# Will this change to a Trainium2 kernel pass its check?

The kernel runs 3 model parts in a row (retnet, t5enc, opt) on the 8 cores of one Trainium2 chip. It is written with Tile and Bass and kept as a source tree under src/, which a build step joins into one file. The check builds it, runs it in the instruction-level simulator with the race detector on, and compares the outputs with a reference. The source before the change passes.

## The change

~~~diff
--- a/src/common/output.py
+++ b/src/common/output.py
@@ -1,7 +1,6 @@
 from concourse import mybir
 from concourse.replica_groups import get_cc_xor_peer_info
-from src.common.costs import EVACUATE
-from src.common.dims import CORES, FS, J, P
+from src.common.dims import CORES, D, FS, J, P
 from src.common.env import BF
 from src.common.evac import copy
 from src.common.transpose import transpose_blocks
@@ -12,36 +11,41 @@
         way = lambda r, arm=arm: get_cc_xor_peer_info(arm.logical - arm.logical % CORES + r, r, node_id_4=arm.node_id_4)
         yield rank, way
 class Results:
-    def __init__(self, env):
-        self.env = env
-    def send(self, index, chunk, rows):
+    def __init__(self, env, fast):
+        self.env, self.fast = env, fast
+    def place(self, index, block):
+        exchange = self.env.exchange
+        if index not in self.fast:
+            return exchange.met[index][block.start : block.stop, :]
+        first, n = block.start % P, block.start // P
+        return exchange.features[1][first : first + block.size, n * D : (n + 1) * D]
+    def send(self, index, chunk, pieces):
         cc, slot = self.env.exchange.cc, self.env.exchange.slots[f"o{index}{chunk.index}"]
-        met = self.env.exchange.met[index]
         for rank, way in arms(self.env):
             to = way(rank)
-            for i, b in enumerate(chunk.blocks):
+            for block, rows in pieces:
                 cc.remote_dma(
-                    met[b.start : b.stop, rank * FS : (rank + 1) * FS], rows(i), remote_sem=slot,
+                    self.place(index, block)[:, rank * FS : (rank + 1) * FS], rows, remote_sem=slot,
                     pid=to.peer_pid, routing_id=to.peer_routing_id, dma_engine_mask=to.peer_dma_mask,
                 )
-    def store(self, index, chunk):
-        env, cc = self.env, self.env.exchange.cc
-        rows = env.exchange.met[index][chunk.start : chunk.stop, :]
+    def store(self, index, chunk, blocks):
+        env, cc, out = self.env, self.env.exchange.cc, self.env.outs[index]
         for rank, way in arms(env):
             if rank == 0:
-                inc = len(chunk.blocks) * sum(way(r).peer_dma_mask.bit_count() for r in range(CORES))
-                cc.wait_inc(env.exchange.slots[f"o{index}{chunk.index}"], inc, acquire=[rows])
-                env.nc.gpsimd.dma_start(out=env.outs[index][chunk.start : chunk.stop, :], in_=rows)
+                inc = len(blocks) * sum(way(r).peer_dma_mask.bit_count() for r in range(CORES))
+                places = [self.place(index, b) for b in blocks]
+                cc.wait_inc(env.exchange.slots[f"o{index}{chunk.index}"], inc, acquire=places)
+                for b, place in zip(blocks, places):
+                    env.nc.gpsimd.dma_start(out=out[b.start : b.stop, :], in_=place)
 def deliver(env, mine, chunk, index, wait):
     env.before_send(60)
-    tiles = []
-    for b in chunk.blocks:
-        tiles.append(env.tile(f"rows_out_{chunk.index}", [P, FS], BF))
-        turned = transpose_blocks(env, "small", [mine[:, j, b.here] for j in range(J)])
-        copy(env, tiles[-1][0 : b.size, :].rearrange("p (j q) -> p j q", q=P), turned)
-        yield 0
-    env.results.send(index, chunk, lambda i: tiles[i][0 : chunk.blocks[i].size, :])
+    blocks = chunk.parts
+    rows = env.tile(f"rows_out_{chunk.index}", [P, len(blocks), FS], BF)
+    for i, b in enumerate(blocks):
+        turned = transpose_blocks(env, "wide", [mine[:, j, b.here] for j in range(J)])
+        copy(env, rows[0 : b.size, i, :].rearrange("p (j q) -> p j q", q=P), turned)
+    yield 0
+    env.results.send(index, chunk, [(b, rows[0 : b.size, i, :]) for i, b in enumerate(blocks)])
     yield wait
-    env.results.store(index, chunk)
-    yield EVACUATE
+    env.results.store(index, chunk, blocks)
 
--- a/src/layout.py
+++ b/src/layout.py
@@ -6,6 +6,7 @@
 from src.t5enc import plan as t5enc
 from src.t5enc.config import EPS as T5_EPS
 LIMIT = 212_800
+FAST = (2,)
 EPSILONS = sorted({RET_EPS, RET_EPS_HEAD, T5_EPS, OPT_EPS})
 _COMMON = [
     ("zeros", 512, 1),
@@ -40,8 +41,8 @@
     ("send_0", 768, 2),
     ("send_1", 768, 2),
     ("send_2", 384, 2),
-    ("rows_out_0", 512, 3),
-    ("rows_out_1", 512, 3),
+    ("rows_out_0", 1536, 1),
+    ("rows_out_1", 1536, 1),
     ("out_0", 1536, 1),
     ("out_1", 1536, 1),
     ("res_0", 3072, 1),
--- a/src/main.py
+++ b/src/main.py
@@ -37,6 +37,6 @@
         env.stream = WeightStream(env, env.arena.pool, layout.LIMIT)
         layout.add_loads(env.stream, ins, lambda: env.t5_done)
         env.vectors = Vectors(env, layout.vectors(ins))
-        env.exchange, env.results = Exchange(env, ctx), Results(env)
+        env.exchange, env.results = Exchange(env, ctx), Results(env, layout.FAST)
         schedule.run(env)
 
--- a/src/opt/layer.py
+++ b/src/opt/layer.py
@@ -60,5 +60,5 @@
             yield from residual.add(env, stream.place, arrivals, stream.x, after, f"opt{i}.b_down")
             if not last:
                 yield from stream.update_mean()
-        yield from output.deliver(env, after, c, 2, 5_000)
+        yield from output.deliver(env, after, c, 2, 4_000)
 
--- a/src/retnet/inputs.py
+++ b/src/retnet/inputs.py
@@ -38,7 +38,7 @@
     out = env.tile(f"res_{chunk.index}", [P, J, chunk.size], F32)
     for i, b in enumerate(chunk.blocks):
         rows = own[:, i, :]
-        turned = transpose_blocks(env, "small", [rows[:, j * P : (j + 1) * P] for j in range(J)])
+        turned = transpose_blocks(env, "wide", [rows[:, j * P : (j + 1) * P] for j in range(J)])
         copy(env, out[:, :, b.here], turned)
     return out
 
--- a/src/retnet/retention.py
+++ b/src/retnet/retention.py
@@ -40,7 +40,7 @@
     yield 3 * EVACUATE
     for i, b in enumerate(blocks):
         gated = norm.gated(i)
-        turned = transpose_blocks(env, "small", [gated[:, e * P : (e + 1) * P] for e in range(config.KV_TILES)])
+        turned = transpose_blocks(env, "wide", [gated[:, e * P : (e + 1) * P] for e in range(config.KV_TILES)])
         copy(env, out[:, :, b.here], turned)
         yield 0
     yield EVACUATE
~~~

## Review

The change moves the delivery of output 2 from exchange.met into exchange.features[1] and moves transposes from the small to the wide banks. Where in src/ are features, met, slots and parts defined and used?

~~~text
$ grep -rnE 'features|\bmet\b|slots|\.parts|parts\b' src
src/retnet/layer.py:41:            self.res[c] = inputs.own_features(env, c, own[c])
src/retnet/inputs.py:37:def own_features(env, chunk, own):
src/common/output.py:18:        cc, slot = self.env.exchange.cc, self.env.exchange.slots[f"o{index}{chunk.index}"]
src/common/output.py:19:        met = self.env.exchange.met[index]
src/common/output.py:24:                    met[b.start : b.stop, rank * FS : (rank + 1) * FS], rows(i), remote_sem=slot,
src/common/output.py:29:        rows = env.exchange.met[index][chunk.start : chunk.stop, :]
src/common/output.py:33:                cc.wait_inc(env.exchange.slots[f"o{index}{chunk.index}"], inc, acquire=[rows])
src/common/dims.py:33:    def parts(self):
src/common/project.py:12:    env.in_partial, parts, arrivals = True, [], []
src/common/project.py:22:        parts.append(out)
src/common/project.py:26:        sums(parts)
src/common/project.py:30:    parts = env.exchange.part_view(place, j)
src/common/project.py:33:    accumulate(env, out, [(env.consts.ident[:], parts[:, r, :]) for r in range(CORES)])
src/common/exchange.py:16:        self.features = [tile(f"h_{c}", [P, KT * ROW]) for c in range(CHUNKS)]
src/common/exchange.py:17:        self.parts = [tile(f"met_{c}", [P, J, CORES, TOKENS]) for c in range(CHUNKS)]
src/common/exchange.py:20:        self.met = [env.nc.dram_tensor(f"met_{i}", list(out.shape), BF) for i, out in enumerate(env.outs)]
src/common/exchange.py:21:        every = [t[:] for t in (*self.features, *self.parts, *self.rows.values())] + [t[:, :] for t in self.met]
src/common/exchange.py:25:        self.slots = dict(zip(names, self.cc.sems))
src/common/exchange.py:27:        inc = self.cc.remote_dma_broadcast_einops(dst, src, remote_sem=self.slots[slot], **pattern)
src/common/exchange.py:30:        self.cc.wait_inc(self.slots[slot], inc, acquire=[dst])
src/common/exchange.py:33:        return place.cut(self.features[place.buffer][:], KT, place.pad)
src/common/exchange.py:35:        tile = self.parts[place.buffer][:, j, :, :]
src/layout.py:54:_parts, _end = stack(_at, *_PARTS)
src/layout.py:60:for _areas in (_parts, _early, _second, *(areas for areas, _ in _layers)):
src/opt/norm.py:26:        def send(parts):
src/opt/norm.py:28:            tiles = [parts[j][:, r, :] for j in range(J) for r in range(CORES)]
src/opt/qkv.py:26:    for b in chunk.parts:
~~~

The first grep showed parts defined in src/common/dims.py at line 33. What are the block sizes and starts in chunk.blocks and chunk.parts, and the values of P, FS, D and KT?

~~~text
$ cat -n src/common/dims.py | sed -n '1,70p'
1	from dataclasses import dataclass
2	P = 128
3	CORES = 8
4	D = 2048
5	KT = D // P
6	FS = D // CORES
7	J = FS // P
8	BANK = 2048
9	EVERY = ("core_a", "core_b", "hbm")
10	@dataclass(frozen=True)
11	class Block:
12	    start: int
13	    size: int
14	    at: int
15	    @property
16	    def here(self):
17	        return slice(self.at, self.at + self.size)
18	    @property
19	    def stop(self):
20	        return self.start + self.size
21	@dataclass(frozen=True)
22	class Chunk:
23	    index: int
24	    start: int
25	    size: int
26	    @property
27	    def stop(self):
28	        return self.start + self.size
29	    @property
30	    def blocks(self):
31	        return [Block(self.start + at, min(P, self.size - at), at) for at in range(0, self.size, P)]
32	    @property
33	    def parts(self):
34	        cuts = [self.start, *range(self.start // P * P + P, self.stop, P), self.stop]
35	        return [Block(a, b - a, a - self.start) for a, b in zip(cuts, cuts[1:])]
36	def chunks(tokens, size):
37	    return [Chunk(i, i * size, size) for i in range(tokens // size)]
~~~

The first grep did not show the memory sizes themselves, only that src/layout.py stacks areas near line 54. At which offsets do the rows_out tiles, the feature buffers and their neighbours lie?

~~~text
$ cat -n src/layout.py | sed -n '1,80p'
1	from src.common.arena import stack
2	from src.opt import plan as opt
3	from src.opt.config import EPS as OPT_EPS
4	from src.retnet import plan as retnet
5	from src.retnet.config import EPS as RET_EPS, EPS_HEAD as RET_EPS_HEAD
6	from src.t5enc import plan as t5enc
7	from src.t5enc.config import EPS as T5_EPS
8	LIMIT = 212_800
9	EPSILONS = sorted({RET_EPS, RET_EPS_HEAD, T5_EPS, OPT_EPS})
10	_COMMON = [
11	    ("zeros", 512, 1),
12	    ("ones", 256, 1),
13	    ("ones32", 512, 1),
14	    ("ident", 256, 1),
15	    ("ident32", 512, 1),
16	    ("flip", 256, 1),
17	    ("flip32", 512, 1),
18	    ("vector_rows", 256, 2),
19	    ("vectors_0", 96, 1),
20	    ("vectors_1", 256, 1),
21	    ("vectors_2", 256, 1),
22	    ("exact_0", 64, 1),
23	    ("exact_1", 128, 1),
24	    ("exact_2", 128, 1),
25	    ("eps", 32, 2),
26	    ("dev_rows_0", 768, 1),
27	    ("dev_rows_2", 768, 1),
28	    ("stat_rows_0", 1536, 1),
29	    ("stat_rows_1", 1536, 1),
30	    ("stat_rows_2", 1536, 1),
31	    ("stat_row", 1536, 2),
32	    ("square_0", 1536, 1),
33	    ("square_1", 1536, 1),
34	    ("column_0", 32, 1),
35	    ("column_1", 32, 1),
36	    ("top", 32, 16),
37	    ("diag", 512, 2),
38	    ("scale_0", 1536, 1),
39	    ("scale_1", 1536, 1),
40	    ("send_0", 768, 2),
41	    ("send_1", 768, 2),
42	    ("send_2", 384, 2),
43	    ("rows_out_0", 512, 3),
44	    ("rows_out_1", 512, 3),
45	    ("out_0", 1536, 1),
46	    ("out_1", 1536, 1),
47	    ("res_0", 3072, 1),
48	    ("res_1", 3072, 1),
49	    ("h_0", 12416, 1),
50	    ("met_0", 12288, 1),
51	]
52	_PARTS = [("part_0", 6144, 1), ("part_1", 6144, 1)]
53	SBUF, _at = stack(0, *_COMMON)
54	_parts, _end = stack(_at, *_PARTS)
55	_early, _early_end = stack(_at, *retnet.EARLY)
56	assert _early_end <= _end
57	_layers = [stack(_end, *areas) for areas in (retnet.AREAS, t5enc.AREAS, opt.AREAS)]
58	assert _layers[2][1] <= stack(_end, *t5enc.BEFORE_OPT)[1]
59	_second, LOW = stack(max(end for _, end in _layers), ("h_1", 12416, 1), ("met_1", 12288, 1))
60	for _areas in (_parts, _early, _second, *(areas for areas, _ in _layers)):
61	    SBUF |= _areas
62	LOW_LATE = _layers[2][1]
63	BANKS = {
64	    "lin": (0, 1, 2),
65	    "wide": (2, 1, 4),
66	    "ret_scores": (2, 1, 2),
67	    "ret_mix": (4, 1, 2),
68	    "t5_scores": (2, 2, 2),
69	    "t5_turn": (6, 1, 2),
70	    "opt_scores": (2, 1, 3),
71	    "opt_turn": (5, 1, 2),
72	    "small": (7, 1, 1),
73	}
74	def add_loads(stream, ins, t5_done):
75	    loads = opt.loads(ins)
76	    stream.add(retnet.loads(ins) + t5enc.loads(ins) + loads[: opt.EARLY], LOW)
77	    for load in loads[opt.EARLY :]:
78	        load.when = t5_done
79	    stream.add(loads[opt.EARLY :], LOW_LATE)
80	def vectors(ins):
~~~

Line 79 of src/layout.py loads late opt weights from LOW_LATE, the end of the opt areas, and line 59 places h_1 above all layer ends, so h_1 may share bytes with late weights. Open hazards: those shared bytes, slot counts, wide banks 2 to 5 against the other banks, Pool order. Which files handle the stream?

~~~text
$ grep -rnE 'WeightStream|LOW|t5_done|release|LIMIT|in_partial|before_send|expected|"wide"|"small"' src
src/main.py:8:from src.common.stream import WeightStream
src/main.py:37:        env.stream = WeightStream(env, env.arena.pool, layout.LIMIT)
src/main.py:38:        layout.add_loads(env.stream, ins, lambda: env.t5_done)
src/retnet/layer.py:24:        env.before_send(0)
src/retnet/layer.py:51:        env.before_send(56)
src/retnet/layer.py:56:        env.before_send(12)
src/retnet/layer.py:63:        env.before_send(19)
src/retnet/inputs.py:24:            turned = transpose_blocks(env, "wide", [rows[:, q * P : (q + 1) * P] for q in range(k, k + HALF)])
src/retnet/inputs.py:41:        turned = transpose_blocks(env, "small", [rows[:, j * P : (j + 1) * P] for j in range(J)])
src/retnet/tables.py:18:            turned = transpose_blocks(env, "wide", [rows[:, b.start // P, :] for b in c.blocks])
src/retnet/retention.py:43:        turned = transpose_blocks(env, "small", [gated[:, e * P : (e + 1) * P] for e in range(config.KV_TILES)])
src/retnet/qkvg.py:12:        banks.append(env.bank("wide"))
src/common/stats.py:6:    c, bank = env.consts, env.bank("small")
src/common/stats.py:13:    bank, row = env.bank("small"), env.tile("stat_row", [1, 1, chunk.size], F32)
src/common/stats.py:18:    bank = env.bank("small")
src/common/stats.py:43:            bank = env.bank("small")
src/common/output.py:36:    env.before_send(60)
src/common/output.py:40:        turned = transpose_blocks(env, "small", [mine[:, j, b.here] for j in range(J)])
src/common/stream.py:23:class WeightStream:
src/common/stream.py:55:        env.expected = sorted(t for t in env.expected if t > env.now - PACE)
src/common/stream.py:56:        for expected in env.expected:
src/common/stream.py:57:            if expected < time + PACE:
src/common/stream.py:58:                time = max(time, expected + PACE)
src/common/project.py:10:    if env.in_partial:
src/common/project.py:11:        yield lambda: not env.in_partial
src/common/project.py:12:    env.in_partial, parts, arrivals = True, [], []
src/common/project.py:17:            env, "wide", weight, moving, range(j, J * CORES, J), n,
src/common/project.py:27:    env.in_partial = False
src/common/project.py:31:    bank = env.bank("wide")
src/common/vectors.py:17:        turned = env.bank("small", [P, 1024], BF)
src/common/env.py:14:        self.turn, self.in_partial, self.t5_done = 0, False, False
src/common/env.py:18:        self.expected = []
src/common/env.py:34:    def before_send(self, microseconds):
src/common/exchange.py:38:        self.env.expected.append(time)
src/layout.py:8:LIMIT = 212_800
src/layout.py:59:_second, LOW = stack(max(end for _, end in _layers), ("h_1", 12416, 1), ("met_1", 12288, 1))
src/layout.py:62:LOW_LATE = _layers[2][1]
src/layout.py:65:    "wide": (2, 1, 4),
src/layout.py:72:    "small": (7, 1, 1),
src/layout.py:74:def add_loads(stream, ins, t5_done):
(50 lines in all)
~~~

The grep answered that weights are placed by src/common/stream.py from line 23, built in src/main.py line 37. How does the stream pick addresses between LOW or LOW_LATE and LIMIT, and when does it load?

~~~text
$ cat -n src/common/stream.py | sed -n '1,80p'
1	from dataclasses import dataclass
2	from math import prod
3	from typing import Any
4	from concourse import mybir
5	from src.common.costs import OVERDUE, PACE
6	from src.common.env import BF
7	USES = 2
8	MIB = 8192
9	SEMAPHORES = 8
10	@dataclass
11	class Load:
12	    name: str
13	    source: Any
14	    tile: Any = None
15	    at: int = 0
16	    size: int = 0
17	    uses: int = USES
18	    section: Any = None
19	    slow: int = 1
20	    when: Any = staticmethod(lambda: True)
21	    def __post_init__(self):
22	        self.size = 2 * prod(self.source.shape[1:])
23	class WeightStream:
24	    def __init__(self, env, pool, high):
25	        self.env, self.pool, self.high = env, pool, high
26	        self.low, self.lows = high, {}
27	        self.waiting, self.live, self.loads, self.asides = [], [], {}, []
28	        self.next = 0.0
29	        self.done_sems = [env.tc.alloc_semaphore(f"load_{i}") for i in range(SEMAPHORES)]
30	        self.begun = 0
31	    def add(self, loads, low):
32	        for load in loads:
33	            assert load.name not in self.loads, load.name
34	            self.loads[load.name] = load
35	            self.lows[load.name] = low
36	            self.waiting.append(load)
37	    def find(self, load):
38	        low, size = self.lows[load.name], load.size
39	        if not self.live:
40	            return low
41	        head, tail = self.live[0].at, self.live[-1].at + self.live[-1].size
42	        if tail > head:
43	            if tail + size <= self.high:
44	                return tail
45	            return low if low + size <= head else None
46	        return tail if tail + size <= head else None
47	    def start(self, most=None):
48	        while most != 0 and self.issue():
49	            most = most and most - 1
50	    def pace(self):
51	        return self.env.now >= self.next_time() and self.begin_next()
52	    def next_time(self):
53	        env = self.env
54	        time = max(self.next, env.fabric, env.now)
55	        env.expected = sorted(t for t in env.expected if t > env.now - PACE)
56	        for expected in env.expected:
57	            if expected < time + PACE:
58	                time = max(time, expected + PACE)
59	        return min(time, max(self.next + OVERDUE, env.now))
60	    def begin_next(self):
61	        env = self.env
62	        if not (load := self.issue()):
63	            return False
64	        self.next = env.now + PACE * load.slow * load.size / MIB
65	        dep = mybir.DependencyInfo(mybir.DependencyClass.Sync, mybir.DependencyReason.DATA)
66	        env.tc.add_manual_dep(load.section, env.last.ins.name, dep, reason="pace of the loads")
67	        return True
68	    def hurry(self):
69	        return self.begin_next()
70	    def aside(self, load, place, when):
71	        self.asides.append((load, place, when))
72	    def issue(self):
73	        if not self.waiting or not self.waiting[0].when() or (at := self.find(self.waiting[0])) is None:
74	            return self.issue_aside()
75	        load = self.waiting.pop(0)
76	        load.at = at
77	        self.live.append(load)
78	        load.tile = self.pool.tile(list(load.source.shape), BF, name=load.name.replace(".", "_"), offset=at)
79	        return self.begin(load)
80	    def issue_aside(self):
~~~

Loads are put at raw offsets in a shared pool as a ring from their low bound to the high bound, at lines 37 to 46 and 78 of src/common/stream.py. The lines seen so far do not show the sizes and order of the opt areas and loads. What do the plans of opt say about AREAS, EARLY and loads?

~~~text
$ grep -rnE . src/opt/plan.py
1:from src.common.arena import Shared
2:from src.common.weights import by_columns, by_rows, rows
3:from src.opt import config
4:def _line(c):
5:    return [
6:        (f"opt_q_{c}", 768, 1),
7:        (f"opt_mixT_{c}", 768, 1),
8:        (f"opt_hid_{c}", 3072, 1),
9:        (f"opt_mean_{c}", 768, 1),
10:        (f"opt_centred_{c}", 1536, 1),
11:        (f"opt_out_{c}", 768, 1),
12:        (f"opt_res_{c}", 1536, 1),
13:    ]
14:AREAS = [
15:    *_line(0),
16:    *_line(1),
17:    ("opt_k", 1536, 2),
18:    ("opt_val", 1536, 2),
19:    ("opt_exp", 768, 4),
20:    ("opt_turned", 2304, 2),
21:    ("opt_mask", 512, 1),
22:    Shared([("opt_pre", 768, 3)], [("opt_mask32", 1024, 1)]),
23:    ("opt_folded", 32, 3),
24:]
25:UP_PIECES = [256] * 4
26:EARLY = 4
27:def loads(ins):
28:    out = []
29:    for i in range(config.LAYERS):
30:        w = {k.removeprefix("opt_w_"): v[i] for k, v in ins.items() if k.startswith("opt_w_")}
31:        for name in ("q", "k", "v"):
32:            out += by_columns(f"opt{i}.{name}", w[name], [256])
33:        out += by_rows(f"opt{i}.o", w["o"], 2)
34:        out += by_columns(f"opt{i}.up", w["up"], UP_PIECES)
35:        out += by_rows(f"opt{i}.down", w["down"], 2)
36:    return out
37:def vectors(ins):
38:    layers = range(config.LAYERS)
39:    group = lambda *names: [([f"opt{i}.{n}" for i in layers], rows(ins[f"opt_{n}"], "l (k p) -> (l k) p")) for n in names]
40:    return group("g_a", "b_q", "b_k", "b_v", "b_o", "g_m", "b_up", "b_down"), group("b_a", "b_m")
~~~

From src/layout.py lines 11 to 52, _COMMON sums to 62112 and the two part areas lift it to 74400; the opt areas add 35168, so LOW_LATE is 109568. Of the areas of the three model parts, the lines seen so far give those of opt only. Which areas does the t5enc plan list, and which end before opt?

~~~text
$ grep -rnE . src/t5enc/plan.py
1:from src.common.weights import by_columns, by_rows, rows
2:def _line(c):
3:    return [(f"t5_q_{c}", 1536, 1), (f"t5_k_{c}", 1536, 1), (f"t5_val_{c}", 1536, 1), (f"t5_mixT_{c}", 1536, 1)]
4:BEFORE_OPT = [("t5_bias", 2816, 4), *_line(0), *_line(1), ("t5_exp", 1536, 3), ("t5_turned", 9216, 1)]
5:AREAS = [*BEFORE_OPT, ("t5_hid_0", 3840, 1), ("t5_hid_1", 3840, 1), ("t5_pre", 1536, 3)]
6:GATE_PIECES = [128] * 5
7:def loads(ins):
8:    w = {k.removeprefix("t5enc_w_"): v for k, v in ins.items() if k.startswith("t5enc_w_")}
9:    out = []
10:    for name in ("q", "k", "v"):
11:        out += by_columns(f"t5.{name}", w[name], [256])
12:    out += by_rows("t5.o", w["o"], 2)
13:    gate, up = by_columns("t5.gate", w["gate"], GATE_PIECES), by_columns("t5.up", w["up"], GATE_PIECES)
14:    for pair in zip(gate, up):
15:        out += pair
16:    return out + by_rows("t5.down", w["down"], 1)
17:def vectors(ins):
18:    return [(["t5.g_a"], rows(ins["t5enc_g_a"])), (["t5.g_m"], rows(ins["t5enc_g_m"]))]
~~~

The t5enc areas end at 124064, and h_1 starts no lower. The lines seen so far do not show the place where t5_done turns true. Which line sets it, who delivers outputs, and which Place calls use buffer 1?

~~~text
$ grep -rnE 't5_done =|Place\(|deliver\(|CHUNKS =|TOKENS =|LAYERS =|HIDDEN|chunks\(' src
src/retnet/config.py:2:TOKENS = 768
src/retnet/config.py:3:CHUNKS = chunks(TOKENS, 384)
src/retnet/config.py:6:HIDDEN = 4096 // 8
src/retnet/config.py:7:HIDDEN_TILES = HIDDEN // P
src/retnet/layer.py:21:        return Place(c, c.index, c.index)
src/retnet/layer.py:69:        yield from output.deliver(env, out, c, 0, 20_000)
src/retnet/mlp.py:11:    hidden = env.tile(f"ret_hid_{chunk.index}", [P, config.HIDDEN_TILES, n], BF)
src/retnet/mlp.py:18:    yield from tiles_by_feature(env, "lin", up, moving, range(config.HIDDEN_TILES), n, evacuate)
src/retnet/mlp.py:21:    moving = [hidden[:, m, :] for m in range(config.HIDDEN_TILES)]
src/common/output.py:35:def deliver(env, mine, chunk, index, wait):
src/common/dims.py:36:def chunks(tokens, size):
src/common/env.py:14:        self.turn, self.in_partial, self.t5_done = 0, False, False
src/common/exchange.py:7:TOKENS = 384
src/opt/config.py:2:TOKENS = 384
src/opt/config.py:3:CHUNKS = chunks(TOKENS, 192)
src/opt/config.py:4:LAYERS = 2
src/opt/config.py:6:HIDDEN = 8192 // 8
src/opt/config.py:7:HIDDEN_TILES = HIDDEN // P
src/opt/layer.py:45:        stream = norm.Stream(env, before, Place(c, 2 * c.index, 0, c.index, pad=2), c)
src/opt/layer.py:53:            h, scale = yield from self.norm(i, "m", config.HIDDEN_TILES, stream, c)
src/opt/layer.py:63:        yield from output.deliver(env, after, c, 2, 5_000)
src/opt/mlp.py:13:    hidden = env.tile(f"opt_hid_{chunk.index}", [P, config.HIDDEN_TILES, n], BF)
src/opt/mlp.py:21:    yield from tiles_by_feature(env, "lin", weight, moving, range(config.HIDDEN_TILES), width, evacuate)
src/opt/mlp.py:23:    moving = [hidden[:, m, :] for m in range(config.HIDDEN_TILES)]
src/t5enc/config.py:2:TOKENS = 768
src/t5enc/config.py:3:CHUNKS = chunks(TOKENS, 384)
src/t5enc/config.py:5:HIDDEN = 5120 // 8
src/t5enc/config.py:6:HIDDEN_TILES = HIDDEN // P
src/t5enc/layer.py:12:        env, place = self.env, Place(c, c.index, c.index)
src/t5enc/layer.py:29:        env.t5_done = self.left == 0
src/t5enc/layer.py:34:        yield from output.deliver(env, out, c, 1, 20_000)
src/t5enc/mlp.py:12:    hidden = env.tile(f"t5_hid_{chunk.index}", [P, config.HIDDEN_TILES, n], BF)
src/t5enc/mlp.py:13:    for m in range(config.HIDDEN_TILES):
src/t5enc/mlp.py:28:    return (yield from partial(env, "t5.down", [hidden[:, m, :] for m in range(config.HIDDEN_TILES)], 1, place, chunk))
~~~

t5_done is set at src/t5enc/layer.py line 29; the late opt loads wait for it, and the lower bound of their ring is 109568. What do docs/ say of overlapping tiles?

~~~text
$ grep -rnE 'shared_outs|overlap|acquire|offset' docs
(library or docs, not printed)
~~~

The lines seen so far do not show the retnet areas, which together with those of t5enc set the base of h_1. What is the exact list, and which pieces do the retnet loads have?

~~~text
$ cat -n src/retnet/plan.py | sed -n '1,40p'
1	from src.common.arena import Shared
2	from src.common.weights import by_columns, by_rows, rows
3	def _line(c, blocks):
4	    return [
5	        Shared(
6	            [(f"ret_angles_{c}", 768, 2), (f"ret_cos_{c}", 1536, 1), (f"ret_sin_{c}", 1536, 1)],
7	            [(f"ret_faded_{c}", blocks * 768, 1)],
8	            [(f"ret_mixT_{c}", 3072, 1)],
9	        ),
10	        (f"ret_q_{c}", 1536, 1),
11	        (f"ret_k_{c}", 1536, 1),
12	        (f"ret_val_{c}", 3072, 1),
13	        (f"ret_gate_{c}", 3072, 1),
14	        Shared([(f"ret_mix_{c}", 2048, 3)], [(f"ret_hid_{c}", 3072, 1)], [(f"ret_own_{c}", 1536, 1)]),
15	        (f"ret_cols_{c}", 32, 4),
16	    ]
17	AREAS = [
18	    *_line(0, 3),
19	    Shared(_line(1, 6), [("trig_rows", 1536, 2)]),
20	    ("ret_fade", 3072, 1),
21	    ("ret_gated", 1024, 2),
22	    ("ret_bn", 32, 4),
23	    Shared([("ret_turn", 1536, 3)], [("x_junk", 4096, 1)], [("fade_gap", 3072, 1)]),
24	]
25	EARLY = [("x_rows", 4096, 3)]
26	def loads(ins):
27	    w = {k.removeprefix("retnet_w_"): v for k, v in ins.items() if k.startswith("retnet_w_")}
28	    return (
29	        by_columns("ret.q", w["q"], [256])
30	        + by_columns("ret.k", w["k"], [256])
31	        + by_rows("ret.v", w["v"], 8)
32	        + by_rows("ret.g", w["g"], 8)
33	        + by_rows("ret.o", w["o"], 2)
34	        + by_rows("ret.up", w["up"], 8)
35	        + by_rows("ret.down", w["down"], 2)
36	    )
37	def vectors(ins):
38	    return [(["ret.g_a"], rows(ins["retnet_g_a"])), (["ret.g_m"], rows(ins["retnet_g_m"]))]
~~~

src/retnet/plan.py gives 124448 as the retnet end and so the base of h_1, which ends at 136864, above LOW_LATE 109568 and below LOW 149152. The docs grep pointed to docs/trainium-docs/programming-models/02-tile.md. What rules follow if an older overlapped tile is used after the newer one's write?

~~~text
$ cat -n docs/trainium-docs/programming-models/02-tile.md | sed -n '46,94p'
(library or docs, not printed)
~~~

Line 48 of 02-tile.md says that tiles placed with offset= may overlap, and that Tile holds back the first write of a tile until every tile that was written before it on the same bytes has been used for the last time. How many bytes does each piece from by_columns and by_rows in src/common/weights.py take?

~~~text
$ grep -rnE . src/common/weights.py
1:from src.common.dims import P
2:from src.common.stream import Load
3:def rows(vector, pattern="(k p) -> k p"):
4:    return vector.rearrange(pattern, p=P)
5:def by_rows(name, weight, per):
6:    view = weight.rearrange("(k p) c -> p k c", p=P)
7:    count = view.shape[1]
8:    return [Load(f"{name}.{i // per}", view[:, i : min(i + per, count), :]) for i in range(0, count, per)]
9:def by_columns(name, weight, widths):
10:    view, at, out = weight.rearrange("(k p) c -> p k c", p=P), 0, []
11:    for i, width in enumerate(widths):
12:        out.append(Load(f"{name}.{i}", view[:, :, at : at + width]))
13:        at += width
14:    return out
15:class Rows:
16:    def __init__(self, stream, name, count, per):
17:        self.names = [f"{name}.{i}" for i in range((count + per - 1) // per)]
18:        self.stream, self.count, self.per = stream, count, per
19:    def pieces(self, m):
20:        return self.names
21:    def leave(self, m):
22:        pass
23:    def row(self, k):
24:        return self.stream.get(self.names[k // self.per])[:, k % self.per, :]
25:    def rows(self):
26:        return [self.row(k) for k in range(self.count)]
27:    def columns(self, m):
28:        return [self.row(k)[:, m * P : (m + 1) * P] for k in range(self.count)]
29:class Columns:
30:    def __init__(self, stream, name, widths):
31:        self.names = [f"{name}.{i}" for i in range(len(widths))]
32:        self.place = [(n, c) for n, width in zip(self.names, widths) for c in range(0, width, P)]
33:        self.stream = stream
34:    def pieces(self, m):
35:        return [self.place[m][0]]
36:    def leave(self, m):
37:        name = self.place[m][0]
38:        if m + 1 == len(self.place) or self.place[m + 1][0] != name:
39:            self.stream.done(name)
40:    def columns(self, m):
(43 lines in all)
~~~

Each opt piece is 8192 bytes by src/common/weights.py and Load.size. Does the check bear out the cycle between h_1 and the late opt loads?

## Verdict

1. The change puts output 2 into features[1] (h_1) instead of DRAM met, merges the rows_out tiles, sends chunk.parts and moves three transposes to the wide banks.
2. Before, the listed Place calls used buffer 0 for opt (src/opt/layer.py:45), so h_1 was finished with t5enc. src/layout.py lines 11 to 59 put h_1 at 124448 to 136864; late opt loads may take bytes from LOW_LATE, 109568, on once t5_done is true.
3. Those are 24 loads less 4 early ones, 20 of 8192 bytes. From LOW, 149152, to 212800 at most 7 fit, then find (src/common/stream.py:37-46) wraps to 109568. The second to fourth pieces there reach h_1.
4. 02-tile.md line 48, on tiles placed with offset=: Tile holds back the first write of a tile until every tile that was written before it on the same bytes has been used for the last time. The last uses of h_1 now lie in the delivery of output 2, which ends with the gpsimd DMAs that store it. They need the opt MLP, which needs those loads. This cycle weighs most: each side waits on the other.
5. Counts: each opt chunk has two parts and two blocks, the increment uses len(blocks), and each chunk has its own slot. Parts start at 0, 128, 192 and 256; columns end at 6144, within 6208. rows_out keeps 1536 bytes. The count and bounds hazards are closed.
6. Open: the wide banks taken in src/retnet/qkvg.py, and the Pool order of two stores. Both weigh less than the cycle.

Forecast: deadlock.

## The check

~~~text
tile_stack_retnet_t5enc_opt.py: 48 modules, 1747 lines
E   concourse.bass_interp.DeadlockException: Deadlock detected!
E   Tile opt0_up_2_7797 (needed by I-17435, InstRemoteWaitInc from src/common/stream.py:91) is waiting for a slot of tag 'offset=117760 bytes=8192 bufs=1 align_bytes=32' of pool 'arena' (bufs=1); live tiles on the bytes of that tag's free slots: h_1_120.
E   If tiles on the same bytes must be live at the same time, give one of them other bytes, for example with offset= or a larger ring window.
Core 0 deadlocked waiting for tile slot opt0_up_2_7797 (space=SB, bytes=1048576, tag=Some("offset=117760 bytes=8192 bufs=1 align_bytes=32_arena_95")) in I-17435
(cores stuck: [0]; every core's waits and its program are in check.log)
1 failed
~~~

## Finding the cause

The check refused the build: load tile opt0_up_2 at offset 117760 found h_1 live on its bytes, which bears out the cycle. Still open is whether wide banks are held across a yield. How long does src/retnet/qkvg.py keep its banks, and does it yield in between?

~~~text
$ grep -rnE . src/retnet/qkvg.py
1:from src.common.dims import KT, P
2:from src.common.env import ACT, ALU, BF, F32
3:from src.common.linear import accumulate, tiles_by_token
4:from src.common.weights import Rows
5:from src.retnet import config
6:def turned(env, name, area, h, cos, sin, chunk):
7:    nc, n = env.nc, chunk.size
8:    yield from env.stream.wait([name])
9:    weight = env.stream.get(name)
10:    banks = []
11:    for first in (0, 1):
12:        banks.append(env.bank("wide"))
13:        pairs = [(weight[:, k, first : config.DK : 2], h[:, k, :]) for k in range(KT)]
14:        accumulate(env, banks[-1][:, 0:n], pairs)
15:    even, odd = banks
16:    out = env.tile(f"{area}_{chunk.index}", [P, 2, n], BF)
17:    for i, (a, b, op) in enumerate(((even, odd, ALU.subtract), (odd, even, ALU.add))):
18:        left, right = env.tile("ret_turn", [P, n], F32), env.tile("ret_turn", [P, n], F32)
19:        nc.vector.tensor_tensor(left[:], a[:, 0:n], cos[:], ALU.mult)
20:        nc.vector.tensor_tensor(right[:], b[:, 0:n], sin[:], ALU.mult)
21:        nc.vector.tensor_tensor(out[:, i, :], left[:], right[:], op)
22:    env.stream.done(name)
23:    yield 0
24:    return out
25:def by_token(env, name, area, h, scale, func, chunk):
26:    weight = Rows(env.stream, name, KT, 8)
27:    out = env.tile(f"{area}_{chunk.index}", [P, len(chunk.blocks), config.DV], BF)
28:    def evacuate(i, block, bank):
29:        if func != ACT.Copy:
30:            env.other_table()
31:        env.nc.scalar.activation(out[:, i, :], bank, func, scale=scale[:, i : i + 1])
32:    tokens = lambda block: [h[:, k, block.here] for k in range(KT)]
33:    yield from tiles_by_token(env, "lin", tokens, weight, config.DV, chunk.blocks, evacuate)
34:    env.stream.done(*weight.names)
35:    return out
36:def run(env, h, scale, cos, sin, chunk):
37:    q = yield from turned(env, "ret.q.0", "ret_q", h, cos, sin, chunk)
38:    k = yield from turned(env, "ret.k.0", "ret_k", h, cos, sin, chunk)
39:    val = yield from by_token(env, "ret.v", "ret_val", h, scale, ACT.Copy, chunk)
40:    gate = yield from by_token(env, "ret.g", "ret_gate", h, scale, ACT.Silu, chunk)
(41 lines in all)
~~~

src/retnet/layer.py was not read yet. What stands in the first 40 lines of src/retnet/layer.py?

~~~text
$ grep -rnE . src/retnet/layer.py
1:from src.common import output, project, residual, stats
2:from src.common.dims import J, P
3:from src.common.env import BF
4:from src.common.exchange import Place
5:from src.retnet import config, inputs, mlp, qkvg, retention, tables
6:BETWEEN = 4000
7:class Layer:
8:    def __init__(self, env):
9:        self.env = env
10:        first, second = config.CHUNKS
11:        self.rows = {first: inputs.load_blocks(env, first)}
12:        env.vectors.load(env.nc.scalar)
13:        angle_rows = tables.load_angles(env)
14:        env.stream.start(4)
15:        self.rows[second] = inputs.load_blocks(env, second)
16:        env.stream.start()
17:        env.vectors.turn()
18:        self.angle_rows, self.angles, self.fade, self.res, self.turned = angle_rows, None, None, {}, {}
19:        self.keys, self.values, self.mixed = [], [], set()
20:    def place(self, c):
21:        return Place(c, c.index, c.index)
22:    def inputs(self):
23:        env = self.env
24:        env.before_send(0)
25:        first, second = config.CHUNKS
26:        views = {c: env.exchange.feature_view(self.place(c)) for c in config.CHUNKS}
27:        scale = yield from inputs.turn(env, views[first], first, self.rows[first], 0)
28:        self.angles = tables.angles(env, self.angle_rows)
29:        self.turned[first] = views[first], scale
30:        core = env.nc.gpsimd.partition_id()
31:        own = {c: inputs.load_own(env, c, core) for c in config.CHUNKS}
32:        for _ in env.vectors.groups[1:]:
33:            env.vectors.load(env.nc.gpsimd)
34:        yield 3 * BETWEEN
35:        scale = yield from inputs.turn(env, views[second], second, self.rows[second], BETWEEN)
36:        self.turned[second] = views[second], scale
37:        fade = tables.start_fade(env)
38:        yield BETWEEN
39:        self.fade = tables.finish_fade(env, fade)
40:        for c in config.CHUNKS:
(69 lines in all)
~~~

The lines seen so far do not show whether linear code yields with a bank open. Does src/common/linear.py yield inside an accumulation?

~~~text
$ grep -rnE . src/common/linear.py
1:from src.common.dims import J, KT
2:ARRIVAL = sorted(range(KT), key=lambda k: k % J)
3:def by_arrival(pairs):
4:    return [pairs[k] for k in ARRIVAL] if len(pairs) == KT else pairs
5:def accumulate(env, out, pairs):
6:    last = len(pairs) - 1
7:    for i, (lhsT, rhs) in enumerate(pairs):
8:        env.matmul(out, lhsT, rhs, i == 0, i == last)
9:def tiles_by_feature(env, area, weight, moving, tiles, width, evacuate):
10:    for m in tiles:
11:        yield from env.stream.wait(weight.pieces(m))
12:        bank = env.bank(area)
13:        accumulate(env, bank[:, 0:width], by_arrival(list(zip(weight.columns(m), moving, strict=True))))
14:        evacuate(m, bank[:, 0:width])
15:        weight.leave(m)
16:        yield 0
17:def tiles_by_token(env, area, tokens, weight, width, blocks, evacuate):
18:    yield from env.stream.wait(weight.names)
19:    for i, block in enumerate(blocks):
20:        bank = env.bank(area)
21:        out = bank[0 : block.size, 0:width]
22:        accumulate(env, out, by_arrival(list(zip(tokens(block), weight.rows(), strict=True))))
23:        evacuate(i, block, out)
24:        yield 0
~~~

The check's output named opt0_up_2, 8192 bytes at 117760, and h_1 as live on bytes of its slot. Which lines in src/ name the bounds LOW, LOW_LATE, _second and _end, which a placement patch would touch?

~~~text
$ grep -rnE 'LOW|_second|_end|_early|\bh_1\b|h_\{c\}' src
src/common/exchange.py:16:        self.features = [tile(f"h_{c}", [P, KT * ROW]) for c in range(CHUNKS)]
src/layout.py:55:_parts, _end = stack(_at, *_PARTS)
src/layout.py:56:_early, _early_end = stack(_at, *retnet.EARLY)
src/layout.py:57:assert _early_end <= _end
src/layout.py:58:_layers = [stack(_end, *areas) for areas in (retnet.AREAS, t5enc.AREAS, opt.AREAS)]
src/layout.py:59:assert _layers[2][1] <= stack(_end, *t5enc.BEFORE_OPT)[1]
src/layout.py:60:_second, LOW = stack(max(end for _, end in _layers), ("h_1", 12416, 1), ("met_1", 12288, 1))
src/layout.py:61:for _areas in (_parts, _early, _second, *(areas for areas, _ in _layers)):
src/layout.py:63:LOW_LATE = _layers[2][1]
src/layout.py:77:    stream.add(retnet.loads(ins) + t5enc.loads(ins) + loads[: opt.EARLY], LOW)
src/layout.py:80:    stream.add(loads[opt.EARLY :], LOW_LATE)
~~~

The listings answer that turned() in qkvg uses the two wide banks it takes before its closing yield and that linear takes and evacuates each bank without one; line 63 of src/layout.py sets LOW_LATE to the end of the opt areas. Does the kernel pass when h_1 lies in _COMMON, below the ring?

The message names opt0_up_2, 8192 bytes at offset 117760, waiting for its slot while h_1 is live. src/layout.py lines 60 and 63 put h_1 at 124448 to 136864 and let late loads use bytes from 109568 on, so the piece at 117760 ends at 125952 and crosses h_1. The added place() in src/common/output.py makes features[1] the place of output 2, which is stored from there at the end of opt. The last use of h_1 thus follows an MLP that needs opt0_up_2, while the load waits for that use. FAST = (2,) set this off. With h_1 in _COMMON the part areas and the areas of the three layers move up by 12416, while met_1 stays at 136864: LOW stays 149152, LOW_LATE becomes 121984, and the late ring holds 11 pieces of 8192 bytes instead of 12.

~~~diff
--- a/src/layout.py
+++ b/src/layout.py
@@ -48,6 +48,7 @@
     ("res_0", 3072, 1),
     ("res_1", 3072, 1),
     ("h_0", 12416, 1),
+    ("h_1", 12416, 1),
     ("met_0", 12288, 1),
 ]
 _PARTS = [("part_0", 6144, 1), ("part_1", 6144, 1)]
@@ -57,7 +58,7 @@
 assert _early_end <= _end
 _layers = [stack(_end, *areas) for areas in (retnet.AREAS, t5enc.AREAS, opt.AREAS)]
 assert _layers[2][1] <= stack(_end, *t5enc.BEFORE_OPT)[1]
-_second, LOW = stack(max(end for _, end in _layers), ("h_1", 12416, 1), ("met_1", 12288, 1))
+_second, LOW = stack(max(end for _, end in _layers), ("met_1", 12288, 1))
 for _areas in (_parts, _early, _second, *(areas for areas, _ in _layers)):
     SBUF |= _areas
 LOW_LATE = _layers[2][1]
~~~

The build likely goes through, since no load can reach h_1, and the 8 cores likely match the reference. The weakest points are the late ring, which is one piece shorter, and the order of remote writes into h_1 against earlier reads on the receiving core.

~~~text
tile_stack_retnet_t5enc_opt.py: 48 modules, 1748 lines
Relative error of output 0 in the simulator: 4.507e-03
Relative error of output 1 in the simulator: 6.092e-03
Relative error of output 2 in the simulator: 7.601e-03
1 passed
~~~

The fix was run again with one part left out at a time (lines of the changed kernel):
- src/layout.py:51: needed; without it: E   KeyError: 'h_1'
- src/layout.py:60: needed; without it: E   concourse.bass_interp.DeadlockException: Deadlock detected!

## Why

The added place() in src/common/output.py makes features[1], the tile h_1, the place of output 2, which is stored from there after the opt layers. In src/layout.py h_1 lay at 124448 to 136864, inside the range of the late opt loads, which began at 109568. The load opt0_up_2, 8192 bytes at 117760, crossed h_1 and waited for it, while the delivery follows an opt MLP that needs this load. Tile's scheduler stopped the build and named both tiles. With h_1 in _COMMON the late range began at 121984, above h_1, and the check passed; with the patch's edit of line 60 left out, it deadlocked again.

In these runs the build deadlocked when h_1 served the delivery after opt on bytes of the late loads, and passed when it did not serve it or lay outside their range.

Read before the verdict: src/common/dims.py:1-70, src/layout.py:1-80, src/common/stream.py:1-80, src/retnet/plan.py:1-40, docs/trainium-docs/programming-models/02-tile.md:46-94.
